# Will this change to a Trainium2 kernel pass its check?

The kernel runs 3 model parts in a row (unet, mamba780, pythia1b) on the 8 cores of one Trainium2 chip. It is written with Tile and Bass and kept as a source tree under src/, which a build step joins into one file. The check builds it, runs it in the instruction-level simulator with the race detector on, and compares the outputs with a reference. The source before the change passes.

## The change

~~~diff
--- a/src/schedule.py
+++ b/src/schedule.py
@@ -153,10 +153,8 @@
     k.sp.wait_ge(k.sem("mg.r24"), 64)
     stream.issue(k, pythia.L_PO, pythia.out(k) + pythia.down(k, 0) + pythia.down(k, 1))
     m_output.sum24(k, b[6])
-    rows.partial_send(k, 0)
     rows.partial_pe(k, 5, b[1], (k.sem("mg.t"), 3))
     rows.copy(k, 5, b[1])
-    rows.partial_send(k, 1)
     p_norm.mean(k, b[6][:, 312:336])
     rows.partial_pe(k, 6, b[2], (k.sem("mg.t"), 4))
     rows.copy(k, 6, b[2])
@@ -172,13 +170,15 @@
         p_qkv.project(k, i, out)
     rows.copy(k, 7, b[7])
     rows.copy(k, 8, b[5])
-    rows.partial_send(k, 2)
-    on_rank0_wait(k, "un.rows", GAIN, "y0.ok")
     k.pe.wait_ge(*rows.copied(k, 3))
     p_qkv.finish(k, b[4][:, 0:96], b[6][:, 0:48], b[0])
     k.pe.wait_ge(*rows.copied(k, 5))
     p_attention.scores(k, b[3], b[1])
     p_attention.softmax(k, b[1])
+    k.pool.wait_ge(*stream.loaded(k, pythia.L_DN1))
+    for j in range(3):
+        rows.partial_send(k, j)
+    on_rank0_wait(k, "un.rows", GAIN, "y0.ok")
     rows.squares_scale(k)
     ffn.up(k, b[0], range(0, 4))
     k.pe.wait_ge(k.sem("pq.dv"), 3)
@@ -187,15 +187,13 @@
     ffn.up(k, b[0], range(4, 8))
     load_table(k, GELU)
     ffn.gelu(k, b[0])
-    for j, bank in ((0, b[2]), (1, b[7])):
-        rows.finish(k, j, bank, rows.copied(k, 8))
-        rows.send(k, y1[j], j)
     p_output.partial(k, b[1])
     p_output.send(k, b[1])
 def last_rows(k, y1):
     b = k.ps
-    rows.finish(k, 2, b[5])
-    rows.send(k, y1[2], 2)
+    for j, bank in ((0, b[2]), (1, b[7]), (2, b[5])):
+        rows.finish(k, j, bank, rows.copied(k, 8))
+        rows.send(k, y1[j], j)
     rows.stored(k, 0)
     rows.stored(k, 1)
     p_output.rows(k, b[0])
~~~

## Review

The diff moves three partial_send calls, a rank 0 wait, and the finish and send of rows 0 and 1 within src/schedule.py. What does the surrounding schedule, to the end of last_rows, issue in which order?

~~~text
$ cat -n src/schedule.py | sed -n '130,209p'
130	    k.pe.wait_ge(k.sem("ms.dv"), 13)
131	    m_output.residual_rows(k, b[4], b[6])
132	    gate.gate(k, 1, b[5])
133	    rows.partial_pe(k, 0, b[7], (k.sem("mo.p24"), 1))
134	    rows.partial_pe(k, 1, b[5], (k.sem("mg.dv"), 2))
135	    p_prep.gains(k)
136	    rows.copy(k, 0, b[7])
137	    rows.copy(k, 1, b[5])
138	    m_output.residual_turn(k, b[0])
139	    gate.turn(k, 1, b[1])
140	    gate.gate(k, 0, b[3])
141	    rows.partial_pe(k, 2, b[4], (k.sem("mo.x"), 3))
142	    gate.turn(k, 0, b[2])
143	    rows.copy(k, 2, b[4])
144	    rows.squares_send(k)
145	    rows.partial_pe(k, 3, b[0], (k.sem("mo.x"), 4))
146	    rows.copy(k, 3, b[0])
147	    load_table(k, SQRT)
148	    rows.partial_pe(k, 4, b[3], (k.sem("mg.out"), 3))
149	    rows.copy(k, 4, b[3])
150	def pythia_layer(k, y1):
151	    b = k.ps
152	    k.sp.wait_ge(k.sem("mo.xp"), 1)
153	    k.sp.wait_ge(k.sem("mg.r24"), 64)
154	    stream.issue(k, pythia.L_PO, pythia.out(k) + pythia.down(k, 0) + pythia.down(k, 1))
155	    m_output.sum24(k, b[6])
156	    rows.partial_send(k, 0)
157	    rows.partial_pe(k, 5, b[1], (k.sem("mg.t"), 3))
158	    rows.copy(k, 5, b[1])
159	    rows.partial_send(k, 1)
160	    p_norm.mean(k, b[6][:, 312:336])
161	    rows.partial_pe(k, 6, b[2], (k.sem("mg.t"), 4))
162	    rows.copy(k, 6, b[2])
163	    p_norm.variance(k, b[6][:, 336:360])
164	    load_table(k, EXP)
165	    rows.partial_pe(k, 7, b[7], rows.copied(k, 0))
166	    rows.partial_pe(k, 8, b[5], rows.copied(k, 1))
167	    p_norm.affine(k, 0, "ha")
168	    p_norm.affine(k, 1, "hm")
169	    p_output.begin(k)
170	    k.pe.wait_ge(*rows.copied(k, 2))
171	    for i, out in enumerate((b[4][:, 0:48], b[4][:, 48:96], b[6][:, 0:48])):
172	        p_qkv.project(k, i, out)
173	    rows.copy(k, 7, b[7])
174	    rows.copy(k, 8, b[5])
175	    rows.partial_send(k, 2)
176	    on_rank0_wait(k, "un.rows", GAIN, "y0.ok")
177	    k.pe.wait_ge(*rows.copied(k, 3))
178	    p_qkv.finish(k, b[4][:, 0:96], b[6][:, 0:48], b[0])
179	    k.pe.wait_ge(*rows.copied(k, 5))
180	    p_attention.scores(k, b[3], b[1])
181	    p_attention.softmax(k, b[1])
182	    rows.squares_scale(k)
183	    ffn.up(k, b[0], range(0, 4))
184	    k.pe.wait_ge(k.sem("pq.dv"), 3)
185	    p_attention.turn(k, b[3], b[4])
186	    p_attention.mix(k, b[6])
187	    ffn.up(k, b[0], range(4, 8))
188	    load_table(k, GELU)
189	    ffn.gelu(k, b[0])
190	    for j, bank in ((0, b[2]), (1, b[7])):
191	        rows.finish(k, j, bank, rows.copied(k, 8))
192	        rows.send(k, y1[j], j)
193	    p_output.partial(k, b[1])
194	    p_output.send(k, b[1])
195	def last_rows(k, y1):
196	    b = k.ps
197	    rows.finish(k, 2, b[5])
198	    rows.send(k, y1[2], 2)
199	    rows.stored(k, 0)
200	    rows.stored(k, 1)
201	    p_output.rows(k, b[0])
202	    rows.stored(k, 2)
203	    k.pool.wait_ge(k.sem("po.own"), 64)
204	    on_rank0_wait(k, "po.y", GAIN, "y2.ok")
205	    for n in (3, 4):
206	        k.pool.wait_ge(*sent(k, n))
207	    k.pool.wait_ge(k.sem("mg.l"), 16 * 12)
208	    k.pool.wait_ge(k.sem("mr.l"), 16 * 3)
209	    sends_done(k, 5)
~~~

The lines show partial_send for rows 0 to 2 placed before the qkv finish, and finish of rows 0 and 1 before p_output.partial. Which file under src/ defines partial_send, finish, send, copied and stored?

~~~text
$ grep -rnE 'def |^(from|import) |rows\.(partial|finish|send|stored|copied|squares)' src/schedule.py
1:from concourse import mybir
2:from src.common import arena, stream
3:from src.common.exchange import GAIN, arrival, on_rank0_wait, sends_done, sent
4:from src.common.kernel import BF
5:from src.common.warm import warm
6:from src.common.tables import EXP, GELU, SILU, SQRT, load_table
7:from src.mamba import conv as m_conv, decay, gate, norm, output as m_output, plan as mamba, prep, proj, rows, ssd
8:from src.pythia import attention as p_attention, ffn, norm as p_norm, output as p_output, plan as pythia, prep as p_prep, qkv as p_qkv
9:from src.unet import attention, conv, load, output, plan as unet
10:from src.unet.config import TAPS
11:def after_sends(k, n, *engs):
14:def after_gather(k, n, *engs):
17:def unet_layer(k):
23:    rows.squares_begin(k)
63:def mamba_stream(k, y0):
67:def mamba_layer(k, y0):
133:    rows.partial_pe(k, 0, b[7], (k.sem("mo.p24"), 1))
134:    rows.partial_pe(k, 1, b[5], (k.sem("mg.dv"), 2))
141:    rows.partial_pe(k, 2, b[4], (k.sem("mo.x"), 3))
144:    rows.squares_send(k)
145:    rows.partial_pe(k, 3, b[0], (k.sem("mo.x"), 4))
148:    rows.partial_pe(k, 4, b[3], (k.sem("mg.out"), 3))
150:def pythia_layer(k, y1):
156:    rows.partial_send(k, 0)
157:    rows.partial_pe(k, 5, b[1], (k.sem("mg.t"), 3))
159:    rows.partial_send(k, 1)
161:    rows.partial_pe(k, 6, b[2], (k.sem("mg.t"), 4))
165:    rows.partial_pe(k, 7, b[7], rows.copied(k, 0))
166:    rows.partial_pe(k, 8, b[5], rows.copied(k, 1))
170:    k.pe.wait_ge(*rows.copied(k, 2))
175:    rows.partial_send(k, 2)
177:    k.pe.wait_ge(*rows.copied(k, 3))
179:    k.pe.wait_ge(*rows.copied(k, 5))
182:    rows.squares_scale(k)
191:        rows.finish(k, j, bank, rows.copied(k, 8))
192:        rows.send(k, y1[j], j)
195:def last_rows(k, y1):
197:    rows.finish(k, 2, b[5])
198:    rows.send(k, y1[2], 2)
199:    rows.stored(k, 0)
(44 lines in all)
~~~

src/schedule.py imports rows from mamba, which gives src/mamba/rows.py. On which engines, queues, banks and semaphores do partial_send, finish, send and stored work?

~~~text
$ cat -n src/mamba/rows.py | sed -n '1,79p'
1	from src.common.exchange import GAIN, deal, on_rank0_wait, to_rank0
2	from src.common.kernel import ALU, AXIS
3	from src.common.roots import by_pool
4	from src.mamba.config import CH, EPS, INNER, ROWS
5	BLOCKS = (2, 1, 0)
6	WHO = "ddadaaaaa"
7	def residual(k):
8	    s, p = k.sb, k.pool
9	    p.wait_ge(k.sem("un.y"), 4)
10	    deal(k, s["rx"][:, :, 0:1280], s["xt"][:, 0:3], "R (S a) i c -> S a i (R c)", k.sem("mr.x"), k.sem("mg.l"))
11	def repeat(k):
12	    k.pool.wait_ge(k.sem("mr.x"), 16)
13	    k.pool.tensor_copy(k.sb["rx"][:, :, 1280:CH], k.sb["rx"][:, :, 0:256]).then_inc(k.sem("mr.dup"), 1)
14	def spread(k, j, bank, *waits):
15	    s, i = k.sb, BLOCKS[j]
16	    for wait in ((k.sem("mr.dup"), 1), *waits):
17	        k.pe.wait_ge(*wait)
18	    for n in range(3):
19	        mm = k.pe.matmul(bank[32 * n : 32 * n + 32, :], s["eye_bf"][0:ROWS, 0:32], s["rx"][:, i, 512 * n : 512 * n + 512], tile_position=(0, 32 * n))
20	    mm.then_inc(k.sem("mr.sp"), 1)
21	    k.act.wait_ge(k.sem("mr.sp"), j + 1)
22	    k.act.copy(s["rxs"][:, i], bank[0:96, :]).then_inc(k.sem("mr.rx"), 1)
23	def squares_begin(k):
24	    k.pool.memset(k.sb["ssr"][:], 1.0)
25	def squares_send(k):
26	    k.pool.wait_ge(k.sem("mg.sq"), 3)
27	    for n in range(3):
28	        deal(k, k.sb["ssr"][32 * n : 32 * n + ROWS], k.sb["ssq"][:], "R (S a) i -> S a R i", k.sem("mr.s"), k.sem("mg.l"))
29	def squares_scale(k):
30	    v, dv, rs = k.dve, k.sem("mr.dv"), k.sb["rs"][:]
31	    v.wait_ge(k.sem("mr.s"), 48)
32	    v.tensor_reduce(rs, k.sb["ssr"][:].rearrange("p r i -> p i r"), AXIS.X, ALU.add).then_inc(dv, 1)
33	    v.wait_ge(dv, 1)
34	    v.tensor_scalar(rs, rs, 1.0 / INNER, EPS, ALU.mult, ALU.add).then_inc(dv, 1)
35	    k.pool.wait_ge(dv, 2)
36	    by_pool(k, rs).then_inc(k.sem("mr.pool"), 1)
37	def copied(k, x):
38	    return k.sem(f"mr.e{WHO[x]}"), WHO[: x + 1].count(WHO[x])
39	def partial_pe(k, x, bank, *waits):
40	    s, pe, i, n = k.sb, k.pe, BLOCKS[x // 3], x % 3
41	    for wait in ((k.sem("mg.t"), 2 + x // 3), *waits):
42	        pe.wait_ge(*wait)
43	    for m in range(3):
44	        mm = pe.matmul(bank[:], s["gT"][:, m, 128 * i : 128 * i + 128], s["wor"][:, m, 512 * n : 512 * n + 512], start=(m == 0), stop=(m == 2))
45	    mm.then_inc(k.sem("mr.pe"), 1)
46	def copy(k, x, bank):
47	    j, n = x // 3, x % 3
48	    eng = {"a": k.act, "d": k.dve}[WHO[x]]
49	    dst = (k.sb["pb"][:, j] if j < 2 else k.sb["pb2"][:])[:, 512 * n : 512 * n + 512]
50	    eng.wait_ge(k.sem("mr.pe"), x + 1)
51	    (eng.copy if WHO[x] == "a" else eng.tensor_copy)(dst, bank[:]).then_inc(copied(k, x)[0], 1)
52	def partial_send(k, j):
53	    k.pool.wait_ge(k.sem("mg.r24"), 64)
54	    for x in range(3 * j, 3 * j + 3):
55	        k.pool.wait_ge(*copied(k, x))
56	    src = k.sb["pb"][:, j] if j < 2 else k.sb["pb2"][:]
57	    deal(k, k.sb["rb"][:, BLOCKS[j]], src, "R (S a) c -> S (R a) c", k.sem(f"mr.r{j}"), k.sem("mr.l"))
58	def finish(k, j, bank, *waits):
59	    s, pe, v, i = k.sb, k.pe, k.dve, BLOCKS[j]
60	    for wait in ((k.sem(f"mr.r{j}"), 16), *waits):
61	        pe.wait_ge(*wait)
62	    for n in range(3):
63	        mm = pe.matmul(bank[32 * n : 32 * n + 32, :], s["pick"][:, 0:32], s["rb"][:, i, 512 * n : 512 * n + 512], tile_position=(0, 32 * n))
64	    mm.then_inc(k.sem("mr.fin"), 1)
65	    for wait in ((k.sem("mr.fin"), j + 1), (k.sem("mr.pool"), 1), (k.sem("mr.rx"), 3)):
66	        v.wait_ge(*wait)
67	    v.scalar_tensor_tensor(s["yb"][0:96, i], bank[0:96, :], s["rs"][:, i : i + 1], s["rxs"][:, i], ALU.mult, ALU.add).then_inc(k.sem("mr.y"), 1)
68	def send(k, dram, j):
69	    out = dram.rearrange("(s a) c -> s a c", s=8)
70	    def moves(r):
71	        return [(out[r, :, 512 * n : 512 * n + 512], k.sb["yb"][32 * n : 32 * n + ROWS, BLOCKS[j]]) for n in range(3)]
72	    k.pool.wait_ge(k.sem("mr.y"), j + 1)
73	    k.act.wait_ge(k.sem("mr.y"), j + 1)
74	    for dst, src in moves(0):
75	        k.act.dma_start(out=dst, in_=src).then_inc(k.sem(f"mo.own{j}"), 16)
76	    to_rank0(k, moves, f"mo.rows{j}")
77	def stored(k, j):
78	    k.pool.wait_ge(k.sem(f"mo.own{j}"), 48)
79	    on_rank0_wait(k, f"mo.rows{j}", GAIN, f"y1.{j}")
~~~

The new pool wait names stream.loaded, from src/common/stream.py. Which semaphore and count does stream.loaded return?

~~~text
$ cat -n src/common/stream.py | sed -n '1,16p'
1	RING = 8
2	TURN = 48
3	def ring(k, i):
4	    return k.sem(f"w{i % RING}")
5	def loaded(k, i):
6	    return ring(k, i), TURN * (i // RING + 1)
7	def issue(k, first, loads):
8	    for i, parts in enumerate(loads, first):
9	        assert len(parts) == 3
10	        if i >= RING:
11	            k.sp.wait_ge(ring(k, i), TURN * (i // RING))
12	        for dst, src in parts:
13	            k.sp.dma_start(out=dst, in_=src).then_inc(ring(k, i), 16)
14	def issue_by(eng, sem, parts):
15	    for dst, src in parts:
16	        eng.dma_start(out=dst, in_=src).then_inc(sem, 16)
~~~

The new wait uses pythia.L_DN1, from src/pythia/plan.py. Is L_DN1 the level of a load that is issued before this wait, and where do tiles of the layer lie?

~~~text
$ cat -n src/pythia/plan.py | sed -n '1,40p'
1	from src.common.arena import pack
2	from src.common.kernel import BF, F32, P
3	from src.mamba.plan import L_KP, LOADS as MAMBA_LOADS
4	from src.pythia.config import CHUNKS, HEAD, NROWS, OWN, TOK, UP
5	PLAN = pack("PK", 0, [("kT", (P, 2, TOK, 128), BF), ("pwq", (P, CHUNKS, HEAD), BF), ("pwk", (P, CHUNKS, HEAD), BF), ("pwv", (P, CHUNKS, HEAD), BF),
6	                      ("vp", (P, TOK, HEAD), BF)])
7	PLAN += pack("MA", 0, [("kp", (P, TOK, HEAD), BF)])
8	PLAN += pack("UW", 0, [("wup", (P, CHUNKS, 128 * UP), BF)])
9	PLAN += pack("UW", 0, [("pbias", (2, 2048), BF)])
10	PLAN += [("wdown", (P, UP, 2048), BF, "MW", 0), ("pwo", (P, 2, 2048), BF, "MW", 32768)]
11	PLAN += pack("SPARE", 3584, [("prow", (NROWS, 128), BF), ("pcol", (P, NROWS), F32), ("rot", (64, 64), BF)])
12	PLAN += pack("UA", 1280, [("y2row", (TOK, 2048), BF)])
13	PLAN += pack("UA", 6400, [
14	    ("xT", (P, CHUNKS, TOK), BF), ("ha", (P, CHUNKS, TOK), BF), ("hm", (P, CHUNKS, TOK), BF), ("pgain", (P, 4, CHUNKS, TOK), BF), ("pt1", (P, CHUNKS, TOK), BF),
15	    ("xf", (P, OWN, TOK), F32), ("xsq", (P, OWN, TOK), BF), ("xh", (P, OWN, TOK), BF), ("rsb", (P, TOK), F32), ("lnm", (P, TOK), F32), ("lnr", (P, TOK), F32),
16	    ("dgs", (TOK, TOK), F32), ("qk", (P, 2, 2, TOK), BF), ("vT", (P, 2, TOK), F32), ("prod", (P, 2, TOK), F32), ("sS", (P, TOK), F32),
17	    ("pe1", (TOK, 130), BF), ("pT", (P, TOK), BF), ("dg2", (TOK, 2, TOK), F32), ("rp", (P, 2, TOK), F32), ("mixT", (P, 2, 32), BF),
18	    ("upb", (P, UP, TOK), F32), ("hid", (P, UP, TOK), BF), ("eye8", (P, 128), BF)])
19	PLAN += pack("MA", 0, [("rv", (TOK, 4, 512), BF), ("po", (P, 512), BF), ("y2s", (P, 512), BF), ("smx", (TOK, 4), F32)])
20	L_VP, L_UP0, L_UP1, L_PO, L_DN0, L_DN1 = range(MAMBA_LOADS, MAMBA_LOADS + 6)
21	def _thirds(dst, src, cuts):
22	    return [(dst[:, a:b], src[:, a:b]) for a, b in zip(cuts, cuts[1:])]
23	def _rows(x):
24	    return x.rearrange("(k p) n -> p k n", p=128)
25	def early(k):
26	    past = k.ins["pythia1b_k_past"].rearrange("b o s e -> s (b o) e")
27	    return [_thirds(k.sb["kp"], past, (0, 8, 16, 24))]
28	def attention(k, x, a, b):
29	    return [(k.sb[f"pw{x}"][:, a:b], _rows(k.ins[f"pythia1b_w_{x}"])[:, a:b])]
30	def values(k):
31	    return [_thirds(k.sb["vp"], k.ins["pythia1b_v_past"].rearrange("b o s e -> s (b o) e"), (0, 8, 16, 24))]
32	def up(k, half):
33	    cuts = (0, 3, 6, 8) if half == 0 else (8, 11, 14, 16)
34	    return [_thirds(k.sb["wup"], _rows(k.ins["pythia1b_w_up"]), cuts)]
35	def down(k, half):
36	    cuts = (0, 2, 3, 4) if half == 0 else (4, 6, 7, 8)
37	    return [_thirds(k.sb["wdown"], _rows(k.ins["pythia1b_w_down"]), cuts)]
38	def out(k):
39	    o, w = _rows(k.ins["pythia1b_w_o"]), k.sb["pwo"]
40	    return [[(w[:, 0], o[:, 0]), (w[:, 1, 0:1024], o[:, 1, 0:1024]), (w[:, 1, 1024:2048], o[:, 1, 1024:2048])]]
~~~

Which banks, engines and waits do begin, partial, send and rows use in src/pythia/output.py?

~~~text
$ cat -n src/pythia/output.py | sed -n '1,55p'
1	from src.common.exchange import deal, to_rank0
2	from src.common.kernel import ALU
3	from src.common.stream import issue_by, loaded
4	from src.pythia.config import TOK, UP
5	from src.pythia.plan import L_DN0, L_DN1, L_PO
6	GROUPS = range(4)
7	def begin(k):
8	    k.dve.tensor_scalar(k.sb["eye8"][:], k.sb["eye"][:], 0.125, None, ALU.mult).then_inc(k.sem("po.dv"), 1)
9	    k.dve.memset(k.sb["mixT"][:, :, TOK:32], 0.0).then_inc(k.sem("po.dv"), 1)
10	def biases(k):
11	    k.sp.wait_ge(k.sem("pf.pe"), 1)
12	    issue_by(k.sp, k.sem("w.b"), [(k.sb["pbias"][i : i + 1, :], k.ins[f"pythia1b_{x}"].unsqueeze(0)) for i, x in enumerate(("b_o", "b_down"))])
13	def partial(k, bank):
14	    s, pe = k.sb, k.pe
15	    def add(g, lhs, rhs, a, b, start=False, stop=False):
16	        n = lhs.shape[1]
17	        return pe.matmul(bank[32 * g : 32 * g + n, a:b], lhs, rhs, start=start, stop=stop, skip_group_check=True, tile_position=(0, 32 * g))
18	    for wait in ((k.sem("po.dv"), 2), (k.sem("pn.ac"), 1), loaded(k, L_PO), (k.sem("pa.dv"), 11)):
19	        pe.wait_ge(*wait)
20	    for m in range(2):
21	        for g in GROUPS:
22	            add(g, s["mixT"][:, m], s["pwo"][:, m, 512 * g : 512 * g + 512], 0, 512, start=(m == 0))
23	    for i in range(4):
24	        for g in GROUPS:
25	            add(g, s["xT"][:, 4 * g + i], s["eye8"][:], 128 * i, 128 * i + 128)
26	    for wait in (loaded(k, L_DN0), loaded(k, L_DN1), (k.sem("pf.ac"), 1)):
27	        pe.wait_ge(*wait)
28	    for j in range(UP):
29	        for g in GROUPS:
30	            mm = add(g, s["hid"][:, j], s["wdown"][:, j, 512 * g : 512 * g + 512], 0, 512, stop=(j == UP - 1))
31	    mm.then_inc(k.sem("po.pe"), 1)
32	def send(k, bank):
33	    s, v, p, dv = k.sb, k.dve, k.pool, k.sem("po.dv")
34	    v.wait_ge(k.sem("po.pe"), 1)
35	    v.tensor_copy(s["po"][:], bank[:]).then_inc(dv, 1)
36	    p.wait_ge(dv, 3)
37	    for g in GROUPS:
38	        deal(k, s["rv"][:, g], s["po"][32 * g : 32 * g + TOK, :], "R (S a) c -> S (R a) c", k.sem("po.r"), k.sem("mg.l"))
39	def rows(k, bank):
40	    s, pe, v, n = k.sb, k.pe, k.dve, TOK // 8
41	    pe.wait_ge(k.sem("po.r"), 64)
42	    pe.wait_ge(k.sem("w.b"), 32)
43	    for lhs, rhs in ((s["pick"][0:TOK, 80:112], lambda g: s["rv"][:, g]), (s["ones_bf"][0:2, 0:32], lambda g: s["pbias"][:, 512 * g : 512 * g + 512])):
44	        for g in GROUPS:
45	            mm = pe.matmul(bank[32 * g : 32 * g + 32, :], lhs, rhs(g), start=(lhs.shape[0] == TOK), stop=(lhs.shape[0] == 2), skip_group_check=True,
46	                           tile_position=(0, 32 * g))
47	    mm.then_inc(k.sem("po.pe"), 1)
48	    v.wait_ge(k.sem("po.pe"), 2)
49	    v.tensor_copy(s["y2s"][:], bank[:]).then_inc(k.sem("po.dv"), 1)
50	    def moves(r):
51	        return [(s["y2row"][n * r : n * r + n, 512 * g : 512 * g + 512], s["y2s"][32 * g : 32 * g + n, :]) for g in GROUPS]
52	    for eng in (k.pool, k.act):
53	        eng.wait_ge(k.sem("po.dv"), 4)
54	    issue_by(k.act, k.sem("po.own"), moves(0))
55	    to_rank0(k, moves, "po.y")
~~~

The mamba rows may share memory with pythia tiles. Where are the tiles of the mamba rows placed in src/mamba/plan.py?

~~~text
$ cat -n src/mamba/plan.py | sed -n '1,65p'
1	from concourse import bass
2	from src.common.arena import pack
3	from src.common.kernel import BF, F32, P
4	from src.mamba.config import BC, CH, CHUNKS, EXTRA, HEADS, LAST, MINE, ROWS, U, WIDTH
5	from src.unet.plan import LOADS as UNET_LOADS
6	KC = CHUNKS + EXTRA
7	PLAN = pack("CONST", 4096, [("tri", (P, 128), F32), ("ones_f", (P, 128), F32), ("mask4", (P, 512), BF), ("mask_f", (P, 512), F32)])
8	PLAN += pack("MW", 0, [("wub", (P, KC, WIDTH), BF), ("wz", (P, KC, MINE), BF), ("wdt", (P, KC, HEADS), BF)])
9	PLAN += pack("CONST", 1632, [("tri_bf", (P, 128), BF), ("dah", (P, 18), BF), ("dal", (P, 18), BF), ("gT24", (P, 3, 32), BF)])
10	PLAN += pack("MO", 0, [("wor", (P, 3, CH), BF)])
11	PLAN += pack("UG", 0, [("rx", (ROWS, 3, CH), BF), ("r24", (96, 2, CH), BF), ("link", (P, 384), BF), ("put2", (P, 2, 128), BF), ("pb", (P, 2, CH), BF),
12	                       ("ssg24", (LAST, 8), F32), ("ssr", (96, 8, 3), F32)])
13	PLAN += pack("UG", 9216, [("yb", (P, 3, 512), BF)])
14	PLAN += pack("UG", 15360, [("p24", (96, 512), BF)])
15	PLAN += pack("MA", 7680, [("rb", (P, 3, CH), BF)])
16	PLAN += pack("UA", 6400, [
17	    ("E", (P, 18, 128), BF), ("vald", (P, 3, MINE), BF), ("vald2", (P, 2, MINE), BF), ("S1", (P, MINE), BF), ("S2", (P, MINE), BF),
18	    ("ysum", (P, 2, MINE), F32)])
19	PLAN += pack("UA", 19456, [("wcol", (P, 10), BF), ("pick", (P, 112), BF)])
20	PLAN += pack("UA", 2560, [("xrow", (LAST, CH), BF), ("xres", (P, 12, LAST), BF)])
21	PLAN += pack("MA", 0, [("sq", (P, CHUNKS, 384), BF)])
22	PLAN += pack("MA", 0, [("sz", (P, 3, MINE), BF), ("mg", (P, 3, MINE), BF), ("gT", (P, 3, 384), BF), ("sqj", (P, MINE), BF)])
23	PLAN += pack("MA", 7680, [("Rb", (P, 384), F32), ("uS", (P, 5, 392), BF), ("valT", (P, 3, 384), BF), ("putT", (P, 384), BF), ("getT", (P, 384), BF)])
24	PLAN += pack("MA", 16992, [
25	    ("dg", (P, 20, 128), BF), ("dskip", (P, 3, 128), BF), ("mvrow", (17, 128), BF), ("trow", (4, 640), BF), ("brow3", (1, 18), BF),
26	    ("gcol", (P, 17), F32), ("tapc", (P, 20), F32), ("b18", (P, 18), F32), ("skc", (P, 3), F32), ("rst", (P, 3), F32),
27	    ("dx", (P, 18), F32), ("dl", (P, 18), F32), ("dt", (P, 18), F32), ("da", (P, 18), F32), ("na", (P, 6), F32), ("nrl", (P, 18), F32),
28	    ("tot", (P, 18), F32), ("er", (P, 18), F32), ("de", (P, 18), F32), ("et", (P, 18), F32), ("ssq", (P, 3), F32),
29	    ("rs", (96, 3), F32), ("rs24", (24, 1), F32), ("pickx", (P, 112), F32)])
30	PLAN += pack("UG", 12288, [("pb2", (P, CH), BF)])
31	PLAN += pack("MA", 16992, [("rxs", (96, 3, 512), BF)])
32	FIRST = UNET_LOADS
33	L_U, L_UX, L_BC, L_BCX, L_KP, L_Z, L_ZX, L_O = range(FIRST, FIRST + 8)
34	LOADS = FIRST + 8
35	def _rows(dst, src):
36	    by = src.rearrange("(r q) n -> r q n", q=160)
37	    return [(dst[:, 0:8], src.rearrange("(r q) n -> q r n", q=160)[0:128])] + [(dst[:, 8 + h], by[:, 128 + h : 160 : 2]) for h in range(2)]
38	def _extra(dst, src):
39	    last = src[1408:1440].rearrange("(c h) n -> c h n", h=2)
40	    return [(dst[:, 10], src[1280:1408]), (dst[0:96, 11], src[1440:1536]), (dst[0:16, 12:14], last)]
41	def loads(k):
42	    wub, w = k.sb["wub"], {x: k.ins[f"mamba780_w_{x}"] for x in "zu"}
43	    mine = w["u"][:, bass.ds(k.rank(k.sp) * MINE, MINE)]
44	    out = []
45	    for dst, src in ((wub[:, :, U:BC], mine), (wub[:, :, BC:WIDTH], w["u"][:, 3072:3328]), (k.sb["wz"], w["z"])):
46	        out += [_rows(dst, src[0:1280]), _extra(dst, src)]
47	    return out[:4], out[4:]
48	def dt_loads(k):
49	    dst, src = k.sb["wdt"], k.ins["mamba780_w_dt"]
50	    return _rows(dst, src[0:1280]) + _extra(dst, src)
51	def output_loads(k):
52	    by = k.ins["mamba780_w_o"].rearrange("(m p) n -> p m n", p=128)
53	    return [[(k.sb["wor"][:, m], by[:, m]) for m in range(3)]]
54	def vectors(k):
55	    s, ins = k.sb, {x: k.ins[f"mamba780_{x}"] for x in ("g_a", "taps", "dt_bias", "a_log", "skip", "g_o")}
56	    g, r = ins["g_a"], s["mvrow"]
57	    by = g[0:1280].rearrange("(r q) -> r q", q=160)
58	    out = [(r[0:8, :], by[:, 0:128], False)]
59	    out += [(r[8 + h : 9 + h, :].rearrange("o (r c) -> o r c", r=8), by[:, 128 + h : 160 : 2].unsqueeze(0), True) for h in range(2)]
60	    out += [(r[10:11, :], g[1280:1408].unsqueeze(0), False), (r[11:12, 0:96], g[1440:1536].unsqueeze(0), False)]
61	    out += [(r[12 + h : 13 + h, 0:16], g[1408 + h : 1440 : 2].unsqueeze(0), True) for h in range(2)]
62	    out += [(r[14:17, :], ins["g_o"].rearrange("(m p) -> m p", p=128), False)]
63	    mine = ins["taps"][:, bass.ds(k.rank(k.act) * MINE, MINE)]
64	    out += [(s["trow"][:, 0:384], mine, False), (s["trow"][:, 384:640], ins["taps"][:, 3072:3328], False)]
65	    return out + [(s["brow3"][:, 6 * i : 6 * i + 6], ins[x].unsqueeze(0), False) for i, x in enumerate(("dt_bias", "a_log", "skip"))]
~~~

These files show rb at MA 7680, rv at MA 0 sharing with kp, sz and mg, and that finish waits mr.r0 and mr.r1 on PE before p_output.partial. Candidate hazards: the deal of rv loses that cross-core wait, pool may block on L_DN1, and banks b[2] and b[7] live longer. The use of sz and mg, which share bytes with rv, is in the gate code of src/mamba/gate.py. Which engine reads mg last and which semaphore follows?

~~~text
$ cat -n src/mamba/gate.py | sed -n '1,36p'
1	from src.common.kernel import ACT, ALU, BF
2	from src.common.turn import columns, turn as turn_blocks
3	from src.mamba.config import MINE
4	def copy_z(k, c, bank):
5	    k.act.wait_ge(k.sem("mj.pe"), 11 - c)
6	    k.act.wait_ge(k.sem("mn.pool"), 1)
7	    k.act.activation(k.sb["sz"][:, c], bank[:, 0:MINE], ACT.Identity, scale=k.sb["rst"][:, c : c + 1]).then_inc(k.sem("mg.z"), 1)
8	def silu(k, c):
9	    k.act.wait_ge(k.sem("mg.z"), 3 - c)
10	    k.act.activation(k.sb["sz"][:, c], k.sb["sz"][:, c], ACT.Silu).then_inc(k.sem("mg.ac"), 1)
11	def gate(k, c, bank):
12	    s, v, a = k.sb, k.dve, k.act
13	    v.wait_ge(k.sem("ms.pe"), 10 - 2 * c)
14	    v.wait_ge(k.sem("mg.ac"), 3 - c)
15	    y = bank[:, 0:MINE]
16	    if c:
17	        v.wait_ge(k.sem("ms.dv"), 14 - c)
18	        v.tensor_tensor(s["ysum"][:, c - 1], y, s["ysum"][:, c - 1], ALU.add).then_inc(k.sem("mg.dv"), 1)
19	        v.wait_ge(k.sem("mg.dv"), 3 - c)
20	        y = s["ysum"][:, c - 1]
21	    v.tensor_tensor(s["mg"][:, c], y, s["sz"][:, c], ALU.mult).then_inc(k.sem("mg.out"), 1)
22	    a.wait_ge(k.sem("mg.out"), 3 - c)
23	    if c < 2:
24	        a.wait_ge(k.sem("mg.sq"), 2 - c)
25	    a.activation(s["sqj"][:], s["mg"][:, c], ACT.Square, accum_out=s["ssq"][:, c : c + 1]).then_inc(k.sem("mg.sq"), 1)
26	def turn(k, c, bank):
27	    s, pe, v, n = k.sb, k.pe, k.dve, 3 - c
28	    b = bank[:].bitcast(BF)
29	    pe.wait_ge(k.sem("mg.out"), n)
30	    turn_blocks(k, zip(columns(b, 3), columns(s["mg"][:, c], 3))).then_inc(k.sem("mg.pe"), 1)
31	    v.wait_ge(k.sem("mg.pe"), n)
32	    src = b[:, 0:384].rearrange("p (m t) -> p m t", m=3)
33	    gain = s["gcol"][:, 14:17].unsqueeze(2)
34	    if c == 2:
35	        v.tensor_tensor(s["gT24"][:, :, 0:24], src[:, :, 104:128], gain.to_broadcast([128, 3, 24]), ALU.mult).then_inc(k.sem("mg.t"), 1)
36	    v.tensor_tensor(s["gT"][:, :, 128 * c : 128 * c + 128], src, gain.to_broadcast([128, 3, 128]), ALU.mult).then_inc(k.sem("mg.t"), 1)
~~~

Pool waits for mg.r24 in partial_send (rows.py 53); the exchange that raises it is likely in src/mamba/output.py. Who increments mg.r24 and after which local work?

~~~text
$ cat -n src/mamba/output.py | sed -n '1,67p'
1	from src.common.exchange import to_all
2	from src.common.kernel import ALU, AXIS, BF
3	from src.common.roots import by_act
4	from src.common.stream import loaded
5	from src.common.turn import columns, turn
6	from src.mamba.config import EPS, INNER, LAST
7	from src.mamba.plan import L_O
8	def residual_rows(k, bank_a, bank_b):
9	    s, a = k.sb, k.act
10	    wide, fold, x = bank_a[:].bitcast(BF), bank_b[:].bitcast(BF), s["xrow"]
11	    rows = columns(wide[0:LAST], 8) + columns(fold[0:LAST], 2)
12	    turn(k, [(dst, s["yT"][:, ch, 384 - LAST : 384]) for ch, dst in enumerate(rows)]).then_inc(k.sem("mo.xp"), 1)
13	    by = x[:, 0:1280].rearrange("p (r q) -> p r q", q=160)
14	    a.wait_ge(k.sem("mo.xp"), 1)
15	    a.copy(by[:, :, 0:128], wide[0:LAST, 0:1024].rearrange("p (r q) -> p r q", q=128))
16	    for h in range(2):
17	        a.copy(by[:, :, 128 + h : 160 : 2], fold[0:LAST, 128 * h : 128 * h + 128].rearrange("p (r c) -> p r c", r=8)).then_inc(k.sem("mo.x"), 1)
18	    a.wait_ge(k.sem("mo.x"), 2)
19	    a.copy(x[:, 1280:1536], x[:, 0:256]).then_inc(k.sem("mo.x"), 1)
20	def residual_turn(k, bank):
21	    s, pe, a, x = k.sb, k.pe, k.act, k.sb["xrow"]
22	    turned = bank[:].bitcast(BF)[:, 0 : 12 * LAST]
23	    pe.wait_ge(k.sem("mo.x"), 3)
24	    turn(k, zip(columns(turned, 12, LAST), columns(x[:], 12))).then_inc(k.sem("mo.xp"), 1)
25	    a.wait_ge(k.sem("mo.xp"), 2)
26	    a.copy(s["xres"][:].rearrange("p c t -> p (c t)"), turned).then_inc(k.sem("mo.x"), 1)
27	def partial24(k, bank):
28	    s, pe, a, p = k.sb, k.pe, k.act, k.pool
29	    pe.wait_ge(*loaded(k, L_O))
30	    pe.wait_ge(k.sem("mg.t"), 1)
31	    for m in range(3):
32	        for n in range(3):
33	            mm = pe.matmul(bank[32 * n : 32 * n + 32, :], s["gT24"][:, m], s["wor"][:, m, 512 * n : 512 * n + 512], start=(m == 0), stop=(m == 2),
34	                           tile_position=(0, 32 * n))
35	    mm.then_inc(k.sem("mo.pe24"), 1)
36	    a.wait_ge(k.sem("mo.pe24"), 1)
37	    a.copy(s["p24"][:], bank[0:96, :]).then_inc(k.sem("mo.p24"), 1)
38	    here, sent = k.sem("mg.r24"), k.sem("mg.l")
39	    p.wait_ge(k.sem("mg.sq"), 1)
40	    to_all(k, s["ssg24"][:].unsqueeze(2), s["ssq"][128 - LAST : 128, 2:3], "R p i -> S p R i", here, sent)
41	    p.wait_ge(k.sem("mo.p24"), 1)
42	    for n in range(3):
43	        to_all(k, s["r24"][:, :, 512 * n : 512 * n + 512], s["p24"][32 * n : 32 * n + LAST, :], "R (h a) c -> S (R a) h c", here, sent, h=2)
44	def sum24(k, bank):
45	    s, pe, v, dv = k.sb, k.pe, k.dve, k.sem("mo.dv24")
46	    bank_s = bank[:, 12 * LAST : 13 * LAST]
47	    pe.wait_ge(k.sem("mg.r24"), 64)
48	    for ch in range(12):
49	        for h in range(2):
50	            mm = pe.matmul(bank[:, LAST * ch : LAST * ch + LAST], s["r24"][:, h, 128 * ch : 128 * ch + 128], s["pick"][0:96, 32 + 24 * h : 56 + 24 * h],
51	                           start=(h == 0), stop=(h == 1))
52	    mm.then_inc(k.sem("mo.pe24"), 1)
53	    v.wait_ge(k.sem("mg.r24"), 64)
54	    v.tensor_reduce(s["rs24"][:], s["ssg24"][:], AXIS.X, ALU.add).then_inc(dv, 1)
55	    v.wait_ge(dv, 1)
56	    v.tensor_scalar(s["dgs"][:], s["eye"][0:LAST, 0:LAST], s["rs24"][:], None, ALU.mult).then_inc(dv, 1)
57	    pe.wait_ge(dv, 2)
58	    pe.matmul(bank_s, s["ones_f"][0:LAST, :], s["dgs"][:]).then_inc(k.sem("mo.pe24"), 1)
59	    v.wait_ge(k.sem("mo.pe24"), 3)
60	    v.tensor_scalar(s["rsb"][:], bank_s, 1.0 / INNER, EPS, ALU.mult, ALU.add).then_inc(dv, 1)
61	    by_act(k, s["rsb"][:], dv, 3, k.sem("mo.rs"), 1)
62	    v.wait_ge(dv, 4)
63	    y = bank[:, 0 : 12 * LAST].rearrange("p (c t) -> p c t", t=LAST)
64	    v.tensor_tensor(s["xf"][:], y, s["rsb"][:].unsqueeze(1).to_broadcast([128, 12, LAST]), ALU.mult).then_inc(dv, 1)
65	    v.wait_ge(dv, 5)
66	    v.wait_ge(k.sem("mo.x"), 4)
67	    v.tensor_tensor(s["xT"][:, 0:12], s["xf"][:], s["xres"][:], ALU.add).then_inc(dv, 1)
~~~

gate.turn(0) reads mg, guarded across cores so far by the mr.r1 wait in finish(1). Deadlock looks unlikely, since no SP wait before L_DN1 needs later pool work. The earlier files named MINE, TOK, ROWS and HEAD without values. What are these constants in src/, so that the byte range of mg and rv can be computed?

~~~text
$ grep -rnE '(MINE|TOK|ROWS|CHUNKS|CH|LAST|OWN|HEADS?|BC|U|P|UP)\b.* = ' src
src/mamba/config.py:1:POS, BLOCKS, CH, INNER, STATE = 384, 3, 1536, 3072, 128
src/mamba/config.py:2:HEADS, HEAD = 6, 64
src/mamba/config.py:3:MINE = HEADS * HEAD
src/mamba/config.py:4:LAST = 24
src/mamba/config.py:5:ROWS = 16
src/mamba/config.py:6:CHUNKS = 10
src/mamba/config.py:9:U, BC, WIDTH = 0, 384, 640
src/mamba/plan.py:33:L_U, L_UX, L_BC, L_BCX, L_KP, L_Z, L_ZX, L_O = range(FIRST, FIRST + 8)
src/pythia/config.py:1:TOK, CH, PAST, HEAD, FF = 24, 2048, 128, 256, 8192
src/pythia/config.py:2:CHUNKS = CH // 128
src/pythia/config.py:3:OWN = 12
src/pythia/config.py:4:UP = FF // 8 // 128
src/pythia/config.py:13:ROWS = (("g_a", 16), ("b_a", 16), ("g_m", 16), ("b_m", 16), ("b_q", 2), ("b_k", 2), ("b_up", 8), ("b_v", 2))
src/pythia/config.py:14:G_A, B_A, G_M, B_M, B_Q, B_K, B_UP, B_V, COS, SIN = 0, 16, 32, 48, 64, 66, 68, 76, 78, 79
src/pythia/config.py:15:NROWS = 80
src/pythia/plan.py:20:L_VP, L_UP0, L_UP1, L_PO, L_DN0, L_DN1 = range(MAMBA_LOADS, MAMBA_LOADS + 6)
src/common/tables.py:1:SILU, EXP_LN, EXP, SQRT, GELU = "silu_and_others", "natural_log_exp_and_others", "exp_and_others", "sqrt_and_others", "gelu_apprx_tanh_and_others"
src/common/kernel.py:4:ALU = mybir.AluOpType
src/common/kernel.py:6:P = 128
src/unet/config.py:1:POS, CH, HEADS, HEAD = 512, 1280, 20, 64
src/unet/config.py:2:MINE = CH // 8
src/unet/config.py:3:CHUNKS = 10
~~~

MINE is 384 and TOK is 24, so mg[:,0] lies at MA 2304 to 3072, inside rv 0 to 4096 on rv's TOK partitions. Which lines in all of src/ touch mr.s, mr.r, mg.sq, mg.r24, mr.x, mr.l or mg.pe and could carry order from the PE turn on one core to another core?

~~~text
$ grep -rnE 'mr\.(s|r|x|l)|mg\.(sq|r24|pe|l|t)"|remote_dma|deal\(|to_all\(|to_rank0\(' src
src/mamba/output.py:30:    pe.wait_ge(k.sem("mg.t"), 1)
src/mamba/output.py:38:    here, sent = k.sem("mg.r24"), k.sem("mg.l")
src/mamba/output.py:39:    p.wait_ge(k.sem("mg.sq"), 1)
src/mamba/output.py:40:    to_all(k, s["ssg24"][:].unsqueeze(2), s["ssq"][128 - LAST : 128, 2:3], "R p i -> S p R i", here, sent)
src/mamba/output.py:43:        to_all(k, s["r24"][:, :, 512 * n : 512 * n + 512], s["p24"][32 * n : 32 * n + LAST, :], "R (h a) c -> S (R a) h c", here, sent, h=2)
src/mamba/output.py:47:    pe.wait_ge(k.sem("mg.r24"), 64)
src/mamba/output.py:53:    v.wait_ge(k.sem("mg.r24"), 64)
src/mamba/rows.py:10:    deal(k, s["rx"][:, :, 0:1280], s["xt"][:, 0:3], "R (S a) i c -> S a i (R c)", k.sem("mr.x"), k.sem("mg.l"))
src/mamba/rows.py:12:    k.pool.wait_ge(k.sem("mr.x"), 16)
src/mamba/rows.py:20:    mm.then_inc(k.sem("mr.sp"), 1)
src/mamba/rows.py:21:    k.act.wait_ge(k.sem("mr.sp"), j + 1)
src/mamba/rows.py:22:    k.act.copy(s["rxs"][:, i], bank[0:96, :]).then_inc(k.sem("mr.rx"), 1)
src/mamba/rows.py:26:    k.pool.wait_ge(k.sem("mg.sq"), 3)
src/mamba/rows.py:28:        deal(k, k.sb["ssr"][32 * n : 32 * n + ROWS], k.sb["ssq"][:], "R (S a) i -> S a R i", k.sem("mr.s"), k.sem("mg.l"))
src/mamba/rows.py:31:    v.wait_ge(k.sem("mr.s"), 48)
src/mamba/rows.py:41:    for wait in ((k.sem("mg.t"), 2 + x // 3), *waits):
src/mamba/rows.py:53:    k.pool.wait_ge(k.sem("mg.r24"), 64)
src/mamba/rows.py:57:    deal(k, k.sb["rb"][:, BLOCKS[j]], src, "R (S a) c -> S (R a) c", k.sem(f"mr.r{j}"), k.sem("mr.l"))
src/mamba/rows.py:60:    for wait in ((k.sem(f"mr.r{j}"), 16), *waits):
src/mamba/rows.py:65:    for wait in ((k.sem("mr.fin"), j + 1), (k.sem("mr.pool"), 1), (k.sem("mr.rx"), 3)):
src/mamba/rows.py:76:    to_rank0(k, moves, f"mo.rows{j}")
src/mamba/gate.py:24:        a.wait_ge(k.sem("mg.sq"), 2 - c)
src/mamba/gate.py:25:    a.activation(s["sqj"][:], s["mg"][:, c], ACT.Square, accum_out=s["ssq"][:, c : c + 1]).then_inc(k.sem("mg.sq"), 1)
src/mamba/gate.py:30:    turn_blocks(k, zip(columns(b, 3), columns(s["mg"][:, c], 3))).then_inc(k.sem("mg.pe"), 1)
src/mamba/gate.py:31:    v.wait_ge(k.sem("mg.pe"), n)
src/mamba/gate.py:35:        v.tensor_tensor(s["gT24"][:, :, 0:24], src[:, :, 104:128], gain.to_broadcast([128, 3, 24]), ALU.mult).then_inc(k.sem("mg.t"), 1)
src/mamba/gate.py:36:    v.tensor_tensor(s["gT"][:, :, 128 * c : 128 * c + 128], src, gain.to_broadcast([128, 3, 128]), ALU.mult).then_inc(k.sem("mg.t"), 1)
src/pythia/output.py:38:        deal(k, s["rv"][:, g], s["po"][32 * g : 32 * g + TOK, :], "R (S a) c -> S (R a) c", k.sem("po.r"), k.sem("mg.l"))
src/pythia/output.py:55:    to_rank0(k, moves, "po.y")
src/schedule.py:125:    rows.spread(k, 2, b[1], (k.sem("mr.rx"), 1))
src/schedule.py:129:    k.pe.wait_ge(k.sem("mg.t"), 2)
src/schedule.py:153:    k.sp.wait_ge(k.sem("mg.r24"), 64)
src/schedule.py:157:    rows.partial_pe(k, 5, b[1], (k.sem("mg.t"), 3))
src/schedule.py:161:    rows.partial_pe(k, 6, b[2], (k.sem("mg.t"), 4))
src/schedule.py:207:    k.pool.wait_ge(k.sem("mg.l"), 16 * 12)
src/schedule.py:208:    k.pool.wait_ge(k.sem("mr.l"), 16 * 3)
src/common/exchange.py:5:def to_all(k, dst, src, pattern, arrived, local, **sizes):
src/common/exchange.py:6:    return k.pool.remote_dma_broadcast_einops(dst, src, remote_sem=arrived, local_sem=local, repeat=pattern, sizes=sizes or None)
src/common/exchange.py:7:def deal(k, dst, src, pattern, arrived, local):
src/common/exchange.py:8:    return k.pool.remote_dma_broadcast_einops(dst, src, remote_sem=arrived, local_sem=local, rearrange=pattern)
(46 lines in all)
~~~

The grep showed mr.r0 to r2 as the signals sent after the partial products. The squares semaphore is one possible chain, by which pool on the sending core learns of the gate on the receiving core. Does the PE turn in src/common/turn.py issue transposes that read mg on PE alone?

~~~text
$ cat -n src/common/turn.py | sed -n '1,8p'
1	def turn(k, blocks):
2	    for dst, src in blocks:
3	        eye = k.sb["eye" if src.dtype != k.sb["eye_bf"][:].dtype else "eye_bf"]
4	        n = src.shape[0]
5	        instruction = k.pe.transpose(dst, src, eye[0:n, 0:n])
6	    return instruction
7	def columns(ap, count, width=128):
8	    return [ap[:, width * i : width * i + width] for i in range(count)]
~~~

src/common/turn.py shows the transposes on k.pe.

## Verdict

1. The change moves the three partial sends after softmax and a pool wait for L_DN1, and the finish calls of rows 0 and 1 after p_output.send.
2. rv takes MA 0 to 4096 (4 x 512 x 2). With MINE 384, sz takes 3 x 384 x 2 = 2304 bytes, so mg[:,0] takes MA 2304 to 3072. gate.turn(0) reads it on PE (gate.py 30, turn.py 5), and p_output.send writes rv on every core.
3. Before, PE waited for mr.r0 and mr.r1 (rows.py 60) ahead of po.pe. mr.r1 follows copied(5) on each sender, and so partial 5, which PE issues after turn(0).
4. Now no mr.r wait stands before po.pe and the rv deal. Among what remains are mg.r24, from partial24, which precedes turn(0), and mr.s, sent after mg.sq 3, an ACT read of mg that does not order the PE transpose. So the rv write from another core is unordered with turn(0). This risk weighs most and likely fires.
5. Deadlock: SP reaches L_DN1 after mo.xp, mg.r24 and ring waits; none needs the moved pool work. Closed.
6. Banks: b[2], b[7] and b[5] are used by finish after copied(8); the calls in between name b[0], b[1], b[3], b[4] and b[6]. Closed.
7. pb, pb2 and yb lie in UG, where the pythia plan places nothing. rb still follows mg.r24. Closed for the lost waits.
8. Open: the detector's rule for remote writes was not read; reporting without overlap in time is likely.

Forecast: data race.

## The check

~~~text
tile_stack_unet_mamba780_pythia1b.py: 39 modules, 1889 lines
E   concourse.bass_interp.WorkerRaceCondition: Worker process crashed during simulation: 4 (exit code 1), 6 (exit code 1)
E   Worker 4 raised bass_rust.RaceCondition: Multi-core race on timed_kernel/rv_251: prior op issued by core 3, current op issued by core 7 (detected on core 3)
E   WRITE(timed_kernel/rv_251) without proper synchronization with prior op READ(timed_kernel/mg_179) which is core 3 PE instruction #1154, but this WRITE is only synchronized with core 3 PE instructions through #1149.
E   Prior Instruction I-2563 :  PE Matmult out=[dt.bfloat16@bank2_set+128:[[1024, 128], [1, 128]]] in=[dt.bfloat16@timed_kernel/eye_bf_97_set:[[128, 128], [1, 128]], dt.bfloat16@timed_kernel/mg_179_set+128:[[1152, 128], [1, 128]]] start_tensor_calc=True stop_tensor_calc=True is_transpose=True tile_size=(128, 128) tile_position=(0, 0)  layer=timed_kernel
E   Current Instruction I-3478 :  PL RemoteDMABroadcastHostgenTriggerAnt out=[dt.bfloat16@timed_kernel/rv_251_set+1024:[[2048, 24], [1, 512]]] in=[dt.bfloat16@timed_kernel/po_252_set+32768:[[512, 24], [1, 512]]] contiguous_bytes=1024 remote_sem=228 remote_sem_name=po_r local_sem_update=SyncUpdate(sync_type='semaphore', id=179, ant_name='mg_l', update_mode='sem-add-imm', update_value=16, update_reg=None) src_stride_d=786432 src_stride_i=262144 src_stride_j=0 dst_stride_s=786432 dst_stride_i=262144 dst_stride_j=0 dim_i=3 dim_j=1 dst_shared=False cce=0 cce_dtype=0 replica_group_size=8 port_peer_only=False  layer=timed_kernel
E   Prior READ AP: PhysicalAccessPattern(ap=[[1152, 128], [1, 128]], offset=128, dtype=dt.bfloat16, dynamic_ap_info=None, memref='timed_kernel/mg_179', memsetref='timed_kernel/mg_179_set', shape_register=None, bass_ap=None)
E   Current WRITE AP: PhysicalAccessPattern(ap=[[2048, 3], [1, 512]], offset=44032, dtype=dt.bfloat16, dynamic_ap_info=None, memref='timed_kernel/rv_251', memsetref='timed_kernel/rv_251_set', shape_register=None, bass_ap=None)
E   Shadow view of prior READ:1104
E   Shadow view of current WRITE:2366
E   Prior Instruction Traceback:
E     File "test_sim_stack_unet_mamba780_pythia1b.py", line 1161, in test_tile_stack_unet_mamba780_pythia1b
E       _rtest()
E     File "test_sim_stack_unet_mamba780_pythia1b.py", line 867, in test_tile_stack_unet_mamba780_pythia1b
E       _ret = tile_stack_unet_mamba780_pythia1b_kernel(tc, ins, outs)
E     File "src/main.py:9, in tile_stack_unet_mamba780_pythia1b_kernel
E       schedule__run(common_kernel__Kernel(tc, ins, outs))
E     File "src/schedule.py:222, in schedule__run
E       schedule__mamba_layer(k, y0)
E     File "src/schedule.py:142, in schedule__mamba_layer
E       mamba_gate__turn(k, 0, b[2])
E     File "src/mamba/gate.py:30, in mamba_gate__turn
E       common_turn__turn(k, zip(common_turn__columns(b, 3), common_turn__columns(s["mg"][:, c], 3))).then_inc(k.sem("mg.pe"), 1)
E     File "src/common/turn.py:5, in common_turn__turn
E       instruction = k.pe.transpose(dst, src, eye[0:n, 0:n])
E   Current Instruction Traceback:
E     File "test_sim_stack_unet_mamba780_pythia1b.py", line 1161, in test_tile_stack_unet_mamba780_pythia1b
E       _rtest()
E     File "test_sim_stack_unet_mamba780_pythia1b.py", line 867, in test_tile_stack_unet_mamba780_pythia1b
E       _ret = tile_stack_unet_mamba780_pythia1b_kernel(tc, ins, outs)
E     File "src/main.py:9, in tile_stack_unet_mamba780_pythia1b_kernel
E       schedule__run(common_kernel__Kernel(tc, ins, outs))
E     File "src/schedule.py:223, in schedule__run
E       schedule__pythia_layer(k, y1)
E     File "src/schedule.py:191, in schedule__pythia_layer
E       pythia_output__send(k, b[1])
E     File "src/pythia/output.py:38, in pythia_output__send
E       common_exchange__deal(k, s["rv"][:, g], s["po"][32 * g : 32 * g + pythia_config__TOK, :], "R (S a) c -> S (R a) c", k.sem("po.r"), k.sem("mg.l"))
E     File "src/common/exchange.py:8, in common_exchange__deal
E       return k.pool.remote_dma_broadcast_einops(dst, src, remote_sem=arrived, local_sem=local, rearrange=pattern)
E     File "concourse/bass.py", line 830, in remote_dma_broadcast_einops
E   (The other workers' errors are in this exception's `raised`, and on stderr.)
1 failed
~~~

## Finding the cause

The check reported the race between the rv deal of src/pythia/output.py:38 and the PE read of mg on core 3, as reasoned. Does the check pass once pool waits for mr.r1, the arrival that follows partial 5 on each sender, before that deal?

The message names a write of rv issued by core 7 and landing on core 3, against core 3 PE instruction #1154, the transpose that reads mg in gate.turn(0) (src/schedule.py:142, src/mamba/gate.py:30). rv covers MA 0 to 4096 and mg[:,0] covers MA 2304 to 3072. The order between the cores came from finish(1): PE waited for mr.r1 16 before p_output.partial, hence before po.pe and the deal at src/pythia/output.py:38, and mr.r1 leaves a core after copied(5), which follows partial 5 and so turn(0) on PE. The change moved the finish loop to last_rows, behind p_output.send. Before the deal there remain, among others, mg.r24, whose matmuls precede turn(0), and mr.s, sent after the ACT squares; neither orders that transpose.

~~~diff
--- a/src/schedule.py
+++ b/src/schedule.py
@@ -188,6 +188,7 @@
     load_table(k, GELU)
     ffn.gelu(k, b[0])
     p_output.partial(k, b[1])
+    k.pool.wait_ge(k.sem("mr.r1"), 16)
     p_output.send(k, b[1])
 def last_rows(k, y1):
     b = k.ps
~~~

The check likely passes: every core's pool holds the rv deal until mr.r1 has arrived from the eight cores, each past turn(0). Every core sends mr.r1 earlier in its own pool order, so no cycle of waits arises. The finish loop stays in last_rows and the partial sends stay late.

~~~text
tile_stack_unet_mamba780_pythia1b.py: 39 modules, 1890 lines
Relative error of output 0 in the simulator: 2.766e-03
Relative error of output 1 in the simulator: 4.697e-03
Relative error of output 2 in the simulator: 5.557e-03
1 passed
~~~

## Why

In src/pythia/output.py line 38, pool deals rv into MA bytes 0 to 4096 of every core, over mg[:,0] at 2304 to 3072, which PE reads in gate.turn(0). Before the change, PE waited for mr.r1 in rows.finish ahead of p_output.partial, and mr.r1 leaves a core after copied(5), whose partial PE issues after that turn. The change moved this finish behind p_output.send, and the check raised RaceCondition: the rv write issued by core 7 against the mg read by core 3 PE. With only a pool wait for mr.r1 at 16 added before p_output.send, the check passed.

In these runs the deal of rv held with an mr.r1 wait ahead of it, on PE through finish or on pool directly, and failed with finish after it and no such wait ahead.

Read before the verdict: src/schedule.py:130-209, src/mamba/rows.py:1-79, src/common/stream.py:1-16, src/pythia/plan.py:1-40, src/pythia/output.py:1-55, src/mamba/plan.py:1-65, src/mamba/gate.py:1-36, src/mamba/output.py:1-67, src/common/turn.py:1-8.
